# Will this change to a Trainium2 kernel pass its check?

The kernel runs 3 model parts in a row (bertl, olmo1, exaone) on the 8 cores of one Trainium2 chip. It is written with Tile and Bass and kept as a source tree under src/, which a build step joins into one file. The check builds it, runs it in the instruction-level simulator with the race detector on, and compares the outputs with a reference. The source before the change passes.

## The change

~~~diff
--- a/src/bertl/config.py
+++ b/src/bertl/config.py
@@ -5,4 +5,5 @@
 GROUPS = (("A", A), ("B", B))
 VECTORS = ("b_o", "b_down", "g_a", "b_a", "g_m", "b_m")
 SPREAD = VECTORS[2:]
+CHUNKS = {"A": ("A0", "A1"), "B": ("B0",)}
 
--- a/src/bertl/ffn.py
+++ b/src/bertl/ffn.py
@@ -1,21 +1,25 @@
-from src.bertl.config import A, B
+from src.bertl.config import A, B, CHUNKS
 from src.common.base import ACT, P
 from src.common.order import end
 def up(k, name):
     nc, t, g = k.nc, k.t, A if name == "A" else B
     made, done = k.pe[0], k.ac[0]
-    xg, hid, n = t[f"b_xg{name}"], t[f"b_hid{name}"], 8 * g.tok
+    hid, n, blocks = t[f"b_hid{name}"], 8 * g.tok, g.width // P
+    tiles = [[(q * blocks + b, f"b_xg{chunk}", (b % 2) * P + q * g.tok) for b in range(2 * i, 2 * i + 2) for q in range(g.parts)] for i, chunk in enumerate(CHUNKS[name])]
+    order = [(j, x) for x in tiles[0] for j in range(4)] if len(tiles) > 1 else []
+    order += [(j, x) for j in range(4) for x in tiles[-1]]
+    left = [8] * 4
     with k.section(f"b_up{name}") as ends:
-        for j in range(4):
-            bank = k.bank[j]
-            for kt in range(8):
-                q, b = divmod(kt, g.width // P)
-                at = b * P + q * g.tok
-                ins = nc.tensor.matmul(bank[:, 0:n], t["b_wup"][:, kt, j::4], xg[:, :, at : at + g.tok], start=kt == 0, stop=kt == 7)
-            made.up(ins)
-            nc.scalar.wait_ge(made.sem, j + 1)
-            done.up(nc.scalar.activation(hid[:, j, :], bank[:, 0:n], ACT.Gelu_apprx_tanh, bias=t["b_bup"][:, j : j + 1], scale=1.0))
-        end(ends, made, xg, t["b_wup"])
+        for i, (j, (kt, xg, at)) in enumerate(order):
+            ins = nc.tensor.matmul(k.bank[j][:, 0:n], t["b_wup"][:, kt, j::4], t[xg][:, :, at : at + g.tok], start=left[j] == 8, stop=left[j] == 1)
+            left[j] -= 1
+            if name == "A" and not i:
+                k.pe[1].up(ins)
+            if not left[j]:
+                made.up(ins)
+                nc.scalar.wait_ge(made.sem, j + 1)
+                done.up(nc.scalar.activation(hid[:, j, :], k.bank[j][:, 0:n], ACT.Gelu_apprx_tanh, bias=t["b_bup"][:, j : j + 1], scale=1.0))
+        end(ends, made, *(t[f"b_xg{chunk}"] for chunk in CHUNKS[name]), t["b_wup"])
         end(ends, done, hid, t["b_bup"], *k.bank[0:4])
 def down(k, name):
     nc, t, g = k.nc, k.t, A if name == "A" else B
--- a/src/bertl/out.py
+++ b/src/bertl/out.py
@@ -1,7 +1,7 @@
-from src.bertl.config import EPS, GROUPS, VECTORS
+from src.bertl.config import CHUNKS, EPS, GROUPS, VECTORS
 from src.common import rows, vectors
 from src.common.order import end
-BANKS = {"A": (0, 1, 2), "B": (3, 4, 5)}
+BANKS = {"A": (0, 1, 2, 7), "B": (3, 4, 5)}
 def project(k):
     nc, t, made = k.nc, k.t, k.pe[0]
     with k.section("b_project") as ends:
@@ -27,14 +27,17 @@
 def norm(k, name, g):
     nc, t = k.nc, k.t
     ve, pe = k.ve[3], k.pe[3]
-    bank, sbank, fbank = (k.bank[i] for i in BANKS[name])
+    bank, sbank, *flips = (k.bank[i] for i in BANKS[name])
     z, x1, tmp = (t[f"b_{n}{name}"] for n in ("z", "x1", "st"))
     with k.section(f"b_norm{name}") as ends:
         rowz = bank[:, 0 : g.width]
         mean, rstd = rows.stats(k, rowz, g, tmp[:], sbank, EPS)
         rows.apply(k, x1[:], rowz, mean, rstd, t[f"b_g_a{name}"][:], t[f"b_b_a{name}"][:], z[:])
-        rows.flip(k, t[f"b_x1t{name}"][:], x1[:], fbank, g.width)
-        end(ends, ve, z, x1, tmp, t[f"b_x1t{name}"], bank, sbank, fbank, t[f"b_g_a{name}"], t[f"b_b_a{name}"], t["eps5"])
+        outs = [t[f"b_x1t{n}"] for n in CHUNKS[name]]
+        rows.flip(k, outs, x1[:], flips, g.width)
+        for i, out in enumerate(reversed(outs)):
+            end(ends, ve, out, at=ve.n - i)
+        end(ends, ve, z, x1, tmp, bank, sbank, *flips, t[f"b_g_a{name}"], t[f"b_b_a{name}"], t["eps5"])
         end(ends, pe, t["ident"], t[g.mean])
         end(ends, k.po[2], t["half"])
 
--- a/src/bertl/plan.py
+++ b/src/bertl/plan.py
@@ -25,13 +25,13 @@
         size = g.width * 2
         rows += [
             (f"b_z{n}", (195 if a else 197) * KB, (P, g.width), F32, "b_out", "b_close"),
-            (f"b_xg{n}", (51 if a else 59) * KB, (P, 8, g.width), BF, "b_out", "b_down"),
             (f"b_hid{n}", (63 if a else 67) * KB, (P, 4, 8 * g.tok), BF, "b_up", "b_down"),
             (f"b_x1{n}", 93 * KB + (0 if a else 1024), (P, g.width), BF, "b_out", "b_close"),
-            (f"b_x1t{n}", 94 * KB + (512 if a else 1536), (P, g.width), BF, "b_out", "b_up"),
             (f"b_st{n}", 98 * KB + (0 if a else 64), (P, 12), F32, "b_out", "b_close"),
             (f"b_y0{n}", 204 * KB + (0 if a else 1024), (P, g.width), BF, "b_close", "o_out"),
         ]
+    for i, n in enumerate(("A0", "A1", "B0")):
+        rows += [(f"b_x1t{n}", 94 * KB + 512 * (i + 1), (P, 256), BF, "b_out", "b_up"), (f"b_xg{n}", (51 + 4 * i) * KB, (P, 8, 256), BF, "b_out", "b_down")]
     for i, (n, g) in enumerate(GROUPS):
         rows += [(f"b_yp{n}", (69 + 8 * i) * KB, (P, 8, 8 * g.tok), BF, "b_down", "b_close")]
         rows += [(f"b_yg{n}", (81 + 8 * i) * KB, (P, 8, 8 * g.tok), BF, "b_down", "b_close")]
--- a/src/common/rows.py
+++ b/src/common/rows.py
@@ -35,14 +35,16 @@
         ve.up(nc.vector.tensor_scalar(out, scratch, rstd, None, ALU.mult))
     else:
         ve.up(nc.vector.scalar_tensor_tensor(out, scratch, rstd, bias, ALU.mult, ALU.add))
-def flip(k, out, src, bank, width):
+def flip(k, outs, src, banks, width):
     nc, t, ve, pe = k.nc, k.t, k.ve[3], k.pe[3]
-    n = width // 128
-    to = bank[:].bitcast(src.dtype)
-    nc.tensor.wait_ge(ve.sem, ve.n)
-    for b in range(n):
-        ins = nc.tensor.transpose(to[:, b * 128 : b * 128 + 128], src[:, b * 128 : b * 128 + 128], t["ident"][:])
-    pe.up(ins)
-    nc.vector.wait_ge(pe.sem, pe.n)
-    ve.up(nc.vector.tensor_copy(out, to[:, 0 : n * 128]))
+    n = width // len(outs)
+    after(nc.tensor, ve)
+    for i, (out, bank) in enumerate(zip(outs, banks)):
+        to = bank[:].bitcast(src.dtype)
+        for at in range(0, n, 128):
+            ins = nc.tensor.transpose(to[:, at : at + 128], src[:, i * n + at : i * n + at + 128], t["ident"][:])
+        pe.up(ins)
+    for i, (out, bank) in enumerate(zip(outs, banks)):
+        nc.vector.wait_ge(pe.sem, pe.n - len(outs) + 1 + i)
+        ve.up(nc.vector.tensor_copy(out[:], bank[:].bitcast(src.dtype)[:, 0:n]))
 
--- a/src/exaone/attend.py
+++ b/src/exaone/attend.py
@@ -23,6 +23,8 @@
     best, total, new, inv = (sm[:, i : i + 1] for i in range(4))
     both, last = [k.bank[6], k.bank[7]], k.bank[4]
     with k.section("e_scores") as ends:
+        ac.up(nc.scalar.activation(t["junk"][:], t["half"][:], ACT.Exp))
+        end(ends, ac, t["junk"], t["half"])
         for b in range(B):
             for par in range(2):
                 e = slice(par * 64, par * 64 + 64)
--- a/src/olmo1/enter.py
+++ b/src/olmo1/enter.py
@@ -10,8 +10,9 @@
         mean, rstd = rows.stats(k, y[:], ENTRY, t["o_st0"][:], k.bank[2], EPS)
         after(nc.vector, k.po[2])
         ve.up(nc.vector.tensor_scalar(n0[:], y[:], mean, rstd, ALU.subtract, ALU.mult))
-        rows.flip(k, t["o_nt"][:], n0[:], k.bank[5], 512)
-        end(ends, ve, y, n0, t["o_nt"], t["o_st0"], k.bank[2], k.bank[5], t["eps6"])
+        rows.flip(k, [t["o_nt0"], t["o_nt1"]], n0[:], [k.bank[5], k.bank[6]], 512)
+        end(ends, ve, t["o_nt0"], at=ve.n - 1)
+        end(ends, ve, y, n0, t["o_nt1"], t["o_st0"], k.bank[2], k.bank[5], k.bank[6], t["eps6"])
         end(ends, pe, t["ident"], t["mean2"])
         end(ends, k.po[2], t["half"])
 def residual(k):
--- a/src/olmo1/ffn.py
+++ b/src/olmo1/ffn.py
@@ -1,31 +1,32 @@
 from src.common.base import ACT, ALU, P
 from src.common.order import after, end
+TILES = [[(4 * q + 2 * c + b, b * P + q * 32) for q in range(4) for b in range(2)] for c in range(2)]
+def step(k, name, n, j, bank, chunk, i):
+    kt, at = TILES[chunk][i]
+    w = k.t[f"o_w{n}{kt // 2}"][:, kt % 2, j * P : (j + 1) * P]
+    return k.nc.tensor.matmul(bank[:, 0:256], w, k.t[f"o_hg{name}{chunk}"][:, :, at : at + 32], start=not chunk and not i, stop=bool(chunk) and i == 7)
 def project(k, name, n, j, bank):
-    for kt in range(16):
-        q, b = divmod(kt, 4)
-        at = b * P + q * 32
-        ins = k.nc.tensor.matmul(bank[:, 0:256], k.t[f"o_w{n}{kt // 2}"][:, kt % 2, j * P : (j + 1) * P], k.t[f"o_hg{name}"][:, :, at : at + 32], start=kt == 0, stop=kt == 15)
+    for chunk in range(2):
+        for i in range(8):
+            ins = step(k, name, n, j, bank, chunk, i)
     return ins
-def several(k, name, n, blocks, banks, made):
-    first = None
-    for kt in range(16):
-        q, b = divmod(kt, 4)
-        at = b * P + q * 32
-        for j, bank in zip(blocks, banks):
-            ins = k.nc.tensor.matmul(bank[:, 0:256], k.t[f"o_w{n}{kt // 2}"][:, kt % 2, j * P : (j + 1) * P], k.t[f"o_hg{name}"][:, :, at : at + 32], start=kt == 0, stop=kt == 15)
-            first = first or ins
-            if kt == 15:
-                made.up(ins)
-    return first
 def gates_first(k, name):
     nc, t = k.nc, k.t
     made, acted, done = k.pe[0], k.ac[0], k.ve[0]
     with k.section(f"o_gates{name}") as ends:
-        k.pe[1].up(several(k, name, "g", range(4), k.bank[0:4], made))
+        for i in range(8):
+            for j in range(4):
+                ins = step(k, name, "g", j, k.bank[j], 0, i)
+                if not i and not j:
+                    k.pe[1].up(ins)
         for j in range(8):
             if j >= 4:
                 nc.tensor.wait_ge(acted.sem, j - 3)
                 made.up(project(k, name, "g", j, k.bank[j % 4]))
+            else:
+                for i in range(8):
+                    ins = step(k, name, "g", j, k.bank[j], 1, i)
+                made.up(ins)
             nc.scalar.wait_ge(made.sem, j + 1)
             acted.up(nc.scalar.activation(t["o_sgA"][:, j, :], k.bank[j % 4][:, 0:256], ACT.Silu))
         end(ends, made, *(t[f"o_wg{i}"] for i in range(8)))
@@ -35,13 +36,13 @@
             nc.vector.wait_ge(made.sem, j + 9)
             nc.vector.wait_ge(acted.sem, j + 1)
             done.up(nc.vector.tensor_tensor(t["o_hid"][:, j, :], k.bank[j % 4][:, 0:256], t["o_sgA"][:, j, :], ALU.mult))
-        end(ends, made, t[f"o_hg{name}"], *(t[f"o_wu{i}"] for i in range(8)))
+        end(ends, made, t[f"o_hg{name}0"], t[f"o_hg{name}1"], *(t[f"o_wu{i}"] for i in range(8)))
         end(ends, done, t["o_sgA"], t["o_hid"], *k.bank[0:4])
 def gate_up(k, name, lo, hi):
     nc, t = k.nc, k.t
     made = {"g": k.pe[0], "u": k.pe[1]}
     acted, done = k.ac[0], k.ve[0]
-    hg, hid, sg = t[f"o_hg{name}"], t["o_hid"], t["o_sg"]
+    hid, sg = t["o_hid"], t["o_sg"]
     with k.section(f"o_up{name}{lo}") as ends:
         used = set()
         for u in range(lo, hi):
@@ -62,7 +63,7 @@
                     after(nc.vector, acted)
                 done.up(nc.vector.tensor_tensor(hid[:, j, :], bank[:, 0:256], sg[:, j % 2, :], ALU.mult))
         last = made["gu"[(hi - 1) % 2]]
-        end(ends, last, hg)
+        end(ends, last, t[f"o_hg{name}0"], t[f"o_hg{name}1"])
         for n in {n for n, _ in used}:
             end(ends, made[n], *(t[f"o_w{n}{i}"] for i in range(8)))
             end(ends, acted if n == "g" else done, sg, *(k.bank[b] for m, b in used if m == n))
--- a/src/olmo1/loads.py
+++ b/src/olmo1/loads.py
@@ -12,11 +12,11 @@
 def output(k, lo, hi, gate=None):
     wo = k.ins["olmo1_w_o"]
     k.stream.feed(f"o_wo{lo}", [(k.t[f"o_wo{i}"], [(k.t[f"o_wo{i}"][:], wo[i * P : (i + 1) * P, :])]) for i in range(lo, hi)], gate=gate, piece=512)
-def hidden(k, n, lo, hi, gate=None, piece=2048):
+def hidden(k, n, which, gate=None, piece=2048):
     src = k.ins["olmo1_w_gate" if n == "g" else "olmo1_w_up"]
-    tiles = [k.t[f"o_w{n}{i}"] for i in range(lo, hi)]
-    parts = [[(x[:, j, :], src[(2 * i + j) * P : (2 * i + j + 1) * P, :]) for j in range(2)] for i, x in zip(range(lo, hi), tiles)]
-    k.stream.feed(f"o_w{n}{lo}", list(zip(tiles, parts)), gate=gate, piece=piece)
+    tiles = [k.t[f"o_w{n}{i}"] for i in which]
+    parts = [[(x[:, j, :], src[(2 * i + j) * P : (2 * i + j + 1) * P, :]) for j in range(2)] for i, x in zip(which, tiles)]
+    k.stream.feed(f"o_w{n}{which[0]}", list(zip(tiles, parts)), gate=gate, piece=piece)
 def gain(k):
     k.stream.feed("o_vec", [(k.t["o_vec"], [(k.t["o_vec"][:], k.ins["olmo1_g_m"][:].rearrange("(q c) -> q c", q=G.parts))])])
 def down(k, gate=None):
--- a/src/olmo1/out.py
+++ b/src/olmo1/out.py
@@ -1,7 +1,7 @@
 from src.common import rows, vectors
 from src.common.order import after, end
 from src.olmo1.config import EPS, G
-BANKS = {"A": (0, 1, 2), "B": (3, 4, 7)}
+BANKS = {"A": (0, 1, 2, 5), "B": (3, 4, 7, 6)}
 def project(k):
     nc, t, made = k.nc, k.t, k.pe[0]
     with k.section("o_project") as ends:
@@ -23,15 +23,16 @@
 def norm(k, name):
     nc, t = k.nc, k.t
     ve, pe, kept = k.ve[3], k.pe[3], k.ac[3]
-    bank, sbank, fbank = (k.bank[i] for i in BANKS[name])
+    bank, sbank, *flips = (k.bank[i] for i in BANKS[name])
     x1, h2, tmp = (t[f"o_{n}{name}"] for n in ("x1", "h2", "st"))
     with k.section(f"o_norm{name}") as ends:
         mean, rstd = rows.stats(k, bank[:], G, tmp[:], sbank, EPS)
         rows.apply(k, h2[:], bank[:], mean, rstd, t["o_gm"][:], None, t["o_u"][:])
         after(nc.scalar, ve)
         kept.up(nc.scalar.copy(x1[:], bank[:]))
-        rows.flip(k, t[f"o_ht{name}"][:], h2[:], fbank, 512)
-        end(ends, ve, h2, tmp, t[f"o_ht{name}"], sbank, fbank, t["o_u"], t["o_gm"], t["eps6"])
+        rows.flip(k, [t[f"o_ht{name}0"], t[f"o_ht{name}1"]], h2[:], flips, 512)
+        end(ends, ve, t[f"o_ht{name}0"], at=ve.n - 1)
+        end(ends, ve, h2, tmp, t[f"o_ht{name}1"], sbank, *flips, t["o_u"], t["o_gm"], t["eps6"])
         end(ends, kept, x1, bank)
         end(ends, pe, t["ident"], t["mean4"])
         end(ends, k.po[2], t["half"])
--- a/src/olmo1/plan.py
+++ b/src/olmo1/plan.py
@@ -1,14 +1,14 @@
 from src.common.arena import KB
 from src.common.base import BF, F32, P
 def table():
-    raw = (("q", 111, "b_up", "b_close"), ("k", 139, "b_up", "b_close"), ("v", 131, "b_close", "o_enter"))
+    raw = (("q", 119, "b_up", "b_close"), ("k", 139, "b_up", "b_close"), ("v", 131, "b_close", "o_enter"))
     rows = [(f"o_raw{n}", at * KB, (P, 16, 256), BF, first, last) for n, at, first, last in raw]
     rows += [("o_wf", 163 * KB, (P, 8, 768), BF, "b_out", "o_qkv"), ("o_fold", 127 * KB, (P, 4, 256), F32, "b_out", "o_enter")]
     rows += [(f"o_cs{i}", (179 + i) * KB, (P, 4, P), BF, "start", "b_flip") for i in range(2)]
     rows += [("vecs", 181 * KB, (48, P), BF, "start", "b_flip"), ("cols", 205 * KB + 512, (P, 48), F32, "b_flip", "end")]
     rows += [("o_cst", 193 * KB, (P, 2, 512), BF, "b_flip", "o_qkv")]
-    rows += [("o_n0", 96 * KB, (P, 512), BF, "b_close", "o_enter"), ("o_nt", 97 * KB, (P, 512), BF, "b_close", "o_enter")]
-    rows += [("o_ng", 175 * KB, (P, 8, 512), BF, "o_enter", "o_qkv")]
+    rows += [("o_n0", 96 * KB, (P, 512), BF, "b_close", "o_enter"), *((f"o_nt{i}", 97 * KB + 512 * i, (P, 256), BF, "b_close", "o_enter") for i in range(2))]
+    rows += [(f"o_ng{i}", (175 + 4 * i) * KB, (P, 8, 256), BF, "o_enter", "o_qkv") for i in range(2)]
     rows += [("o_rope", 183 * KB, (P, 4, 512), BF, "o_qkv", "o_qkv")]
     rows += [(f"o_{n}{h}", (187 + 2 * h + i) * KB, (P, 512), BF, "o_qkv", "o_attend") for h in range(2) for i, n in enumerate("qk")]
     rows += [("o_v", 191 * KB, (P, 4, 256), BF, "o_qkv", "o_attend")]
@@ -17,7 +17,7 @@
     rows += [("o_mix", 198 * KB, (P, 8, 2, 64), BF, "o_attend", "o_out"), ("o_got", 200 * KB, (P, 8, 2, 64), BF, "o_attend", "o_out")]
     rows += [("o_sm", 205 * KB + 704, (P, 2, 4), F32, "o_attend", "o_attend"), ("o_inv", 205 * KB + 736, (P, 4, 2), BF, "o_attend", "o_attend")]
     rows += [("o_st0", 205 * KB + 768, (P, 12), F32, "b_close", "o_enter")]
-    rows += [(f"o_wo{i}", (99 + 4 * i) * KB, (P, 2048), BF, "b_close" if i < 3 else "o_qkv", "o_out") for i in range(16)]
+    rows += [(f"o_wo{i}", (99 + 4 * i) * KB, (P, 2048), BF, "b_up" if i < 4 else "b_close" if i < 5 else "o_qkv", "o_out") for i in range(16)]
     rows += [(f"o_wg{i}", (35 + 4 * i) * KB, (P, 2, 1024), BF, "o_qkv", "o_upB") for i in range(8)]
     rows += [(f"o_wu{i}", (67 + 4 * i) * KB, (P, 2, 1024), BF, "o_ffnA", "o_upB") for i in range(8)]
     rows += [(f"o_wd{j}", (99 + 4 * j) * KB, (P, 2048), BF, "o_ffnA", "o_downB") for j in range(8)]
@@ -30,8 +30,8 @@
             (f"o_yd{n}", (202 + i) * KB, (P, 512), BF, "o_enter", "o_out"),
             (f"o_x1{n}", (167 + 2 * i) * KB, (P, 512), F32, "o_out", "o_close" + n),
             (f"o_h2{n}", (171 + i) * KB, (P, 512), BF, "o_out", "o_out"),
-            (f"o_ht{n}", (173 + i) * KB, (P, 512), BF, "o_out", "o_ffnA"),
-            (f"o_hg{n}", (176 + 8 * i) * KB, (P, 8, 512), BF, "o_out", "o_ffnA" if n == "A" else "o_upB"),
+            *((f"o_ht{n}{c}", (173 + i) * KB + 512 * c, (P, 256), BF, "o_out", "o_ffnA") for c in range(2)),
+            *((f"o_hg{n}{c}", (176 + 8 * i + 4 * c) * KB, (P, 8, 256), BF, "o_out", "o_ffnA" if n == "A" else "o_upB") for c in range(2)),
             (f"o_st{n}", 205 * KB + 832 + 64 * i, (P, 12), F32, "o_out", "o_out"),
         ]
     rows += [("o_y1A", 164 * KB, (P, 512), BF, "o_closeA", "end"), ("o_allA", 51 * KB, (P, 8, 512), BF, "e_out", "end")]
--- a/src/olmo1/qkv.py
+++ b/src/olmo1/qkv.py
@@ -7,39 +7,43 @@
     made, swapped, valued, _ = k.pe
     raw, out_v = k.ac[0], k.ac[1]
     first, turned = k.ve[0], k.ve[1]
-    ng, wf, cst = t["o_ng"], t["o_wf"], t["o_cst"]
+    wf, cst = t["o_wf"], t["o_cst"]
     rope = t["o_rope"]
     qbank, sbank, vbank = [k.bank[i] for i in (0, 1, 4, 5)], [k.bank[i] for i in (6, 7)], [k.bank[i] for i in (2, 3)]
     with k.section("o_qkv") as ends:
-        def project(u):
+        def tiles(chunk):
+            return [(4 * q + 2 * chunk + b, b * 128 + q * 64) for b in range(2) for q in range(2)]
+        def project(u, chunk):
             h, n = TURNED[u]
             col = (0 if n == "q" else 256) + 128 * h
-            for kt in range(8):
-                q, b = divmod(kt, 4)
-                at = b * 128 + q * 64
-                ins = nc.tensor.matmul(qbank[u][:], wf[:, kt, col : col + 128], ng[:, :, at : at + 64], start=kt == 0, stop=kt == 7)
-            made.up(ins)
-        def values(i):
+            for i, (kt, at) in enumerate(tiles(chunk)):
+                ins = nc.tensor.matmul(qbank[u][:], wf[:, kt, col : col + 128], t[f"o_ng{chunk}"][:, :, at : at + 64], start=not chunk and not i, stop=bool(chunk) and i == 3)
+            return ins
+        def values(i, chunk):
             for r in range(4):
                 part = slice(r % 2 * 64, r % 2 * 64 + 64)
-                for kt in range(8):
-                    q, b = divmod(kt, 4)
-                    at = b * 128 + q * 64
-                    ins = nc.tensor.matmul(vbank[i][part, r // 2 * 256 : r // 2 * 256 + 256], ng[:, 4 * i + r, at : at + 64], wf[:, kt, 512:768], start=kt == 0, stop=kt == 7)
-            valued.up(ins)
+                for j, (kt, at) in enumerate(tiles(chunk)):
+                    first = not chunk and not j and r < 2
+                    ins = nc.tensor.matmul(vbank[i][part, r // 2 * 256 : r // 2 * 256 + 256], t[f"o_ng{chunk}"][:, 4 * i + r, at : at + 64], wf[:, kt, 512:768], start=first, stop=bool(chunk) and j == 3, skip_group_check=True)
+            return ins
         def swap(u):
             nc.tensor.wait_ge(raw.sem, u + 1)
             if u >= 2:
                 nc.tensor.wait_ge(turned.sem, u - 1)
             swapped.up(nc.tensor.matmul(sbank[u % 2][:], t["swap"][:], rope[:, u % 2, :], start=True, stop=True))
-        project(0)
-        project(1)
-        values(0)
+        k.pe[3].up(project(0, 0))
+        for u in range(1, 4):
+            project(u, 0)
+        for i in range(2):
+            values(i, 0)
+        made.up(project(0, 1))
+        made.up(project(1, 1))
+        valued.up(values(0, 1))
         swap(0)
         swap(1)
-        values(1)
-        project(2)
-        project(3)
+        valued.up(values(1, 1))
+        made.up(project(2, 1))
+        made.up(project(3, 1))
         swap(2)
         swap(3)
         k.ac[2].up(nc.scalar.activation(t["junk"][:], t["half"][:], ACT.Exp))
@@ -63,8 +67,7 @@
             k.ve[2].up(second)
             nc.vector.wait_ge(k.ve[2].sem, u + 1)
             turned.up(nc.vector.tensor_tensor(t[f"o_{n}{h}"][:], rope[:, 2, :], rope[:, 3, :], ALU.add))
-        end(ends, swapped, ng, wf, t["swap"])
-        end(ends, valued, ng, wf)
+        end(ends, swapped, t["o_ng0"], t["o_ng1"], wf, t["swap"])
         end(ends, raw, *qbank)
         end(ends, out_v, t["o_v"], *vbank)
         end(ends, turned, rope, cst, *sbank, *(t[f"o_{n}{h}"] for h, n in TURNED))
--- a/src/schedule.py
+++ b/src/schedule.py
@@ -1,6 +1,6 @@
 from src.bertl import attend as b_attend, close as b_close, ffn as b_ffn, flip as b_flip, loads as b_loads, out as b_out
 from src.bertl import plan as b_plan
-from src.bertl.config import GROUPS
+from src.bertl.config import CHUNKS, GROUPS
 from src.common import consts
 from src.common.base import BF
 from src.common.exchange import gather, meeting, scatter
@@ -36,14 +36,15 @@
         scatter(m, 0, t["b_got"][:], t["b_mix"][:])
     b_out.spread(k, ("g_a", "b_a"))
     b_out.project(k)
-    with meeting(k, [t["b_xgA"], t["b_xgB"]]) as m:
+    with meeting(k, [t[f"b_xg{c}"] for c in ("A0", "A1", "B0")]) as m:
         for i, (n, g) in enumerate(GROUPS):
             b_out.norm(k, n, g)
-            gather(m, i, t[f"b_xg{n}"][:], t[f"b_x1t{n}"][:])
+            for j, c in enumerate(CHUNKS[n]):
+                gather(m, 2 * i + j, t[f"b_xg{c}"][:], t[f"b_x1t{c}"][:])
     b_out.spread(k, ("g_m", "b_m"))
     bridge(k, 7, 16)
-    o_loads.projections(k, "qk", gate=(k.pe[0], 1))
-    e_loads.past(k, "k")
+    o_loads.projections(k, "qk", gate=(k.pe[1], 1))
+    o_loads.output(k, 0, 4)
     b_ffn.up(k, "A")
     with meeting(k, [t["b_ygA"], t["b_ygB"]]) as m:
         for i, n in enumerate("AB"):
@@ -53,11 +54,12 @@
             scatter(m, i, t[f"b_yg{n}"][:], t[f"b_yp{n}"][:])
             o_fold.run(k, "qk"[i])
     o_loads.projections(k, "v", gate=(k.pe[1], 1))
-    o_loads.output(k, 0, 3)
+    o_loads.output(k, 4, 5)
     b_close.run(k, "A")
-    with meeting(k, [t["o_ng"]]) as m:
+    with meeting(k, [t["o_ng0"], t["o_ng1"]]) as m:
         o_enter.run(k)
-        gather(m, 0, t["o_ng"][:], t["o_nt"][:])
+        for c in range(2):
+            gather(m, c, t[f"o_ng{c}"][:], t[f"o_nt{c}"][:])
     b_close.run(k, "B")
     o_enter.residual(k)
     o_fold.run(k, "v")
@@ -65,8 +67,8 @@
 def olmo1(k):
     t = k.t
     o_loads.gain(k)
-    o_loads.output(k, 3, 16, gate=(k.pe[0], 1))
-    o_loads.hidden(k, "g", 0, 4, piece=512)
+    o_loads.output(k, 5, 16, gate=(k.pe[3], 1))
+    o_loads.hidden(k, "g", (0, 2, 4, 6), piece=512)
     o_qkv.run(k)
     y0 = {n: k.nc.dram_tensor(f"y0{n}", [8, 128, g.width], BF) for n, g in GROUPS}
     with meeting(k, list(y0.values()), "first0") as m:
@@ -77,15 +79,17 @@
         scatter(m, 0, t["o_got"][:].rearrange("p r h c -> p r (h c)"), t["o_mix"][:].rearrange("p s h c -> p s (h c)"))
     o_out.spread(k)
     bridge(k, 7, 12)
+    e_loads.past(k, "k", gate=(k.pe[1], 1))
     o_out.project(k)
-    with meeting(k, [t["o_hgA"], t["o_hgB"]]) as m:
+    with meeting(k, [t[f"o_hg{n}{c}"] for n in "AB" for c in range(2)]) as m:
         for i, n in enumerate("AB"):
             o_out.norm(k, n)
-            gather(m, i, t[f"o_hg{n}"][:], t[f"o_ht{n}"][:])
+            for c in range(2):
+                gather(m, 2 * i + c, t[f"o_hg{n}{c}"][:], t[f"o_ht{n}{c}"][:])
     e_keys.run(k)
     bridge(k, 5, 6)
-    o_loads.hidden(k, "g", 4, 8, gate=(k.pe[1], 1))
-    o_loads.hidden(k, "u", 0, 8)
+    o_loads.hidden(k, "g", (1, 3, 5, 7), gate=(k.pe[1], 1))
+    o_loads.hidden(k, "u", range(8))
     o_loads.down(k)
     e_loads.queries(k)
     o_ffn.gates_first(k, "A")
@@ -101,11 +105,10 @@
         k.stores.put(k.outs[0][at : at + g.tok, col], own[part, :])
         rest = k.outs[0][at + g.tok : at + 8 * g.tok, col].rearrange("(r i) c -> r i c", i=g.tok)
         k.stores.put(rest, others[1:8, part, :])
-def send_rows(k, half=None):
+def send_rows(k, m, i, half=None):
     name, part = ("o_allA", slice(0, 128)) if half is None else (f"o_allB{half}", slice(64 * half, 64 * half + 64))
     to, src = k.t[name], o_close.target(k, "A" if half is None else "B", half)
-    with meeting(k, [to], "first_" + name) as m:
-        to_first(k, m, 0, to[:], lambda r: [(to[part, r, :], src[part, :])])
+    to_first(k, m, i, to[:], lambda r: [(to[part, r, :], src[part, :])])
 def store_rows(k, name, quarters):
     for q in quarters:
         part = slice(32 * q, 32 * q + 32)
@@ -118,7 +121,7 @@
 def group_b(k):
     t = k.t
     e_loads.small(k)
-    o_ffn.gate_up(k, "B", 0, 2)
+    o_ffn.gate_up(k, "B", 0, 4)
     o_close.run(k, "A", 0)
     o_close.run(k, "A", 1)
     with meeting(k, [t["e_xg"]], "e") as m:
@@ -126,48 +129,49 @@
         gather(m, 0, t["e_xg"][:], t["e_xs"][:])
     e_loads.past(k, "v", gate=(k.pe[0], 1))
     e_loads.tiles(k, "e_wo", "exaone_w_o")
-    o_ffn.gate_up(k, "B", 2, 5)
+    o_ffn.gate_up(k, "B", 4, 7)
     e_qkv.run(k)
-    o_ffn.gate_up(k, "B", 5, 8)
+    o_ffn.gate_up(k, "B", 7, 10)
     e_attend.turn(k)
-    o_ffn.gate_up(k, "B", 8, 9)
     e_attend.scores(k)
     e_loads.tiles(k, "e_wg", "exaone_w_gate")
     e_loads.up(k, 0, 3)
-    o_ffn.gate_up(k, "B", 9, 12)
+    o_ffn.gate_up(k, "B", 10, 14)
     e_attend.flip(k)
     e_attend.mix(k)
     e_loads.up(k, 3, 4)
-    o_ffn.gate_up(k, "B", 12, 13)
     with meeting(k, [t["e_parts0"]], "e") as m:
         e_out.partial(k, "a", "e_wo", 2, "e_mT")
         gather(m, 0, t["e_parts0"][:], t["e_part"][:])
-    o_ffn.gate_up(k, "B", 13, 16)
-    send_rows(k)
+    o_ffn.gate_up(k, "B", 14, 16)
+    with meeting(k, [t["o_allA"]], "first_A") as m:
+        send_rows(k, m, 0)
     e_loads.tiles(k, "e_wd", "exaone_w_down", gate=(k.pe[3], 1))
     store_rows(k, "A", range(4))
-    e_out.total(k, "a", "e_parts0")
-    o_ffn.down(k, "B", 0, 2)
-    e_out.add_norm(k, "a", 16)
     with meeting(k, [t["o_yg0"]]) as m:
-        o_ffn.down(k, "B", 2, 6)
-        e_ffn.run(k)
-        o_ffn.down(k, "B", 6, 8)
+        o_ffn.down(k, "B", 0, 3)
+        e_out.total(k, "a", "e_parts0")
+        o_ffn.down(k, "B", 3, 5)
+        e_out.add_norm(k, "a", 16)
+        o_ffn.down(k, "B", 5, 8)
         scatter(m, 0, t["o_yg0"][:], t["o_yp0"][:])
+    e_ffn.run(k)
+    o_ffn.down(k, "B", 8, 10)
     with meeting(k, [t["e_parts1"]], "e") as m:
         e_out.partial(k, "m", "e_wd", 4, "e_hid")
         gather(m, 0, t["e_parts1"][:], t["e_part"][:])
     with meeting(k, [t["o_yg1"]]) as m:
-        o_ffn.down(k, "B", 8, 12)
+        o_ffn.down(k, "B", 10, 14)
         o_close.run(k, "B", 0)
-        o_ffn.down(k, "B", 12, 16)
+        o_ffn.down(k, "B", 14, 16)
         scatter(m, 0, t["o_yg1"][:], t["o_yp1"][:])
-    send_rows(k, 0)
-    store_rows(k, "B", (0, 1))
-    e_out.total(k, "m", "e_parts1")
-    e_out.add_norm(k, "m", 32)
-    o_close.run(k, "B", 1)
-    send_rows(k, 1)
+    with meeting(k, [t["o_allB0"], t["o_allB1"]], "first_B") as m:
+        send_rows(k, m, 0, 0)
+        store_rows(k, "B", (0, 1))
+        e_out.total(k, "m", "e_parts1")
+        e_out.add_norm(k, "m", 32)
+        o_close.run(k, "B", 1)
+        send_rows(k, m, 1, 1)
     e_close.run(k)
     k.stores.put(k.outs[2][:, :], t["e_row"][:].rearrange("i h p c -> i (h p c)"))
     store_rows(k, "B", (2, 3))
~~~

## Review

The diff splits the gather tiles into chunks, moves weight loads and changes further arena rows (o_rawq and o_wo0 to o_wo4). The first question is how src/schedule.py orders sections, meetings and loads around these changes.

~~~text
$ cat -n src/schedule.py | sed -n '1,80p'
1	from src.bertl import attend as b_attend, close as b_close, ffn as b_ffn, flip as b_flip, loads as b_loads, out as b_out
2	from src.bertl import plan as b_plan
3	from src.bertl.config import GROUPS
4	from src.common import consts
5	from src.common.base import BF
6	from src.common.exchange import gather, meeting, scatter
7	from src.common.first import Stores, to_first
8	from src.common.warm import bridge
9	from src.exaone import attend as e_attend, close as e_close, ffn as e_ffn, keys as e_keys, loads as e_loads, out as e_out
10	from src.exaone import plan as e_plan, qkv as e_qkv
11	from src.olmo1 import attend as o_attend, close as o_close, enter as o_enter, ffn as o_ffn, fold as o_fold, loads as o_loads, out as o_out
12	from src.olmo1 import plan as o_plan, qkv as o_qkv, tables as o_tables
13	LIFE = ["start", "b_flip", "b_qkv", "b_attend", "b_out", "b_up", "b_down", "b_close", "o_enter", "o_qkv", "o_attend", "o_out", "e_keys"]
14	LIFE += ["o_ffnA", "o_closeA", "e_qkv", "e_attend", "e_flip", "e_mix", "o_upB", "e_out", "e_norm", "e_ffn", "o_downB", "o_closeB", "e_close", "end"]
15	def place(k, arena):
16	    for table in (consts.table("start", "end"), b_plan.table(), o_plan.table(), e_plan.table()):
17	        arena.place(table, LIFE)
18	def run(k):
19	    k.stores = Stores(k)
20	    bertl(k)
21	    olmo1(k)
22	    group_b(k)
23	def bertl(k):
24	    t = k.t
25	    b_loads.first(k)
26	    consts.make(k.nc, t)
27	    b_loads.vectors(k)
28	    o_loads.first(k)
29	    b_loads.second(k, gate=(k.pe[2], 2))
30	    bridge(k, 7, 14)
31	    b_flip.run(k)
32	    b_attend.run(k)
33	    o_tables.run(k)
34	    bridge(k, 7, 10)
35	    with meeting(k, [t["b_got"]]) as m:
36	        scatter(m, 0, t["b_got"][:], t["b_mix"][:])
37	    b_out.spread(k, ("g_a", "b_a"))
38	    b_out.project(k)
39	    with meeting(k, [t["b_xgA"], t["b_xgB"]]) as m:
40	        for i, (n, g) in enumerate(GROUPS):
41	            b_out.norm(k, n, g)
42	            gather(m, i, t[f"b_xg{n}"][:], t[f"b_x1t{n}"][:])
43	    b_out.spread(k, ("g_m", "b_m"))
44	    bridge(k, 7, 16)
45	    o_loads.projections(k, "qk", gate=(k.pe[0], 1))
46	    e_loads.past(k, "k")
47	    b_ffn.up(k, "A")
48	    with meeting(k, [t["b_ygA"], t["b_ygB"]]) as m:
49	        for i, n in enumerate("AB"):
50	            if i:
51	                b_ffn.up(k, n)
52	            b_ffn.down(k, n)
53	            scatter(m, i, t[f"b_yg{n}"][:], t[f"b_yp{n}"][:])
54	            o_fold.run(k, "qk"[i])
55	    o_loads.projections(k, "v", gate=(k.pe[1], 1))
56	    o_loads.output(k, 0, 3)
57	    b_close.run(k, "A")
58	    with meeting(k, [t["o_ng"]]) as m:
59	        o_enter.run(k)
60	        gather(m, 0, t["o_ng"][:], t["o_nt"][:])
61	    b_close.run(k, "B")
62	    o_enter.residual(k)
63	    o_fold.run(k, "v")
64	    bridge(k, 7, 16)
65	def olmo1(k):
66	    t = k.t
67	    o_loads.gain(k)
68	    o_loads.output(k, 3, 16, gate=(k.pe[0], 1))
69	    o_loads.hidden(k, "g", 0, 4, piece=512)
70	    o_qkv.run(k)
71	    y0 = {n: k.nc.dram_tensor(f"y0{n}", [8, 128, g.width], BF) for n, g in GROUPS}
72	    with meeting(k, list(y0.values()), "first0") as m:
73	        for i, n in enumerate("AB"):
74	            to_first(k, m, i, y0[n][:, :, :], lambda r: [(y0[n][r, :, :], t[f"b_y0{n}"][:])])
75	    o_attend.run(k)
76	    with meeting(k, [t["o_got"]]) as m:
77	        scatter(m, 0, t["o_got"][:].rearrange("p r h c -> p r (h c)"), t["o_mix"][:].rearrange("p s h c -> p s (h c)"))
78	    o_out.spread(k)
79	    bridge(k, 7, 12)
80	    o_out.project(k)
~~~

Lines 39 to 80 show one meeting for b_xg and one for o_ng, with norm B after the gather of A. BANKS for bertl A now includes bank 7, which bridge(k, 7, 16) also uses. The question is how meeting and gather use counts and slots.

~~~text
$ cat -n src/common/exchange.py | sed -n '1,80p'
1	from contextlib import contextmanager
2	from src.common.base import GROUP
3	@contextmanager
4	def meeting(k, recvs, stream=None):
5	    with k.tc.collective(replica_groups=GROUP, shared_outs=[r[:] for r in recvs], sems=len(recvs), stream=stream) as cc:
6	        yield cc
7	def scatter(cc, i, recv, send):
8	    n = cc.remote_dma_broadcast_einops(recv, send, remote_sem=cc.sems[i], rearrange="R p S f -> S p R f")
9	    cc.wait_inc(cc.sems[i], n, acquire=[recv])
10	def gather(cc, i, recv, send):
11	    n = cc.remote_dma_broadcast_einops(recv, send, remote_sem=cc.sems[i], repeat="R p f -> S p R f")
12	    cc.wait_inc(cc.sems[i], n, acquire=[recv])
13	def gather_dram(cc, i, recv, send):
14	    n = cc.remote_dma_broadcast_einops(recv, send, remote_sem=cc.sems[i], repeat="R p f -> S R p f")
15	    cc.wait_inc(cc.sems[i], n, acquire=[recv])
~~~

The question is what the shared order, base, first, stream and warm files contain for section, end, after, the counts and bridge.

~~~text
$ grep -rnE '^(class|def|    def|        self\.)|limit|MAX|sem_|wait_ge|range\(' src/common
src/common/first.py:4:def to_first(k, cc, i, recv, sends):
src/common/first.py:13:            masks = [get_cc_xor_peer_info(arm.logical ^ r, r).peer_dma_mask for r in range(1, CORES)]
src/common/first.py:16:class Stores:
src/common/first.py:17:    def __init__(self, k):
src/common/first.py:18:        self.k, self.pid = k, k.nc.sync.partition_id()
src/common/first.py:19:    def put(self, out, src):
src/common/first.py:20:        self.k.nc.sync.dma_start(out=out, in_=src, cond=self.pid == 0)
src/common/warm.py:3:def fill(k, bank, n):
src/common/warm.py:5:    for _ in range(n):
src/common/warm.py:8:def bridge(k, bank, n):
src/common/base.py:9:GROUP = [list(range(CORES))]
src/common/arena.py:4:class Arena:
src/common/arena.py:5:    def __init__(self, k, stack):
src/common/arena.py:6:        self.k, nc = k, k.nc
src/common/arena.py:8:        self.base, self.placed = nc.sbuf_base - SIZE, []
src/common/arena.py:9:        k.bank = [nc.alloc_psum_tensor(f"bank{i}", [P, 512], F32) for i in range(8)]
src/common/arena.py:10:    def place(self, table, life):
src/common/arena.py:19:def _product(shape):
src/common/stream.py:2:class Stream:
src/common/stream.py:3:    def __init__(self, k):
src/common/stream.py:4:        self.k, self.i = k, 0
src/common/stream.py:5:        self.sems = [k.tc.alloc_semaphore(f"load{i}") for i in range(RING)]
src/common/stream.py:6:    def feed(self, name, loads, queue=None, gate=None, piece=65536):
src/common/stream.py:9:        for i in range(0, len(loads), RING):
src/common/stream.py:13:                    queue.wait_ge(gate[0].sem, gate[0].past + gate[0].n + gate[1])
src/common/order.py:2:class Count:
src/common/order.py:3:    def __init__(self, tc, name):
src/common/order.py:4:        self.sem, self.n, self.past = tc.alloc_semaphore(name), 0, 0
src/common/order.py:5:    def up(self, ins, by=1):
src/common/order.py:7:        self.n += by
src/common/order.py:9:class Kit:
src/common/order.py:10:    def __init__(self, tc, ins, outs):
src/common/order.py:11:        self.tc, self.nc, self.ins, self.outs = tc, tc.nc, ins, outs
src/common/order.py:13:            setattr(self, name, [Count(tc, f"{name}{i}") for i in range(n)])
src/common/order.py:14:        self.counts = [*self.pe, *self.ac, *self.ve, *self.po]
src/common/order.py:15:        self.t = {}
src/common/order.py:17:    def section(self, name):
src/common/order.py:28:def end(ends, count, *tensors, at=None):
src/common/order.py:30:def after(engine, count):
src/common/order.py:31:    engine.wait_ge(count.sem, count.n)
(90 lines in all)
~~~

The exchange file showed that each gather uses its own meeting semaphore and acquires recv. The grep showed that stream.py line 13 waits at past plus n plus gate[1]. The question is how sections reset counts and what end registers with its at argument.

~~~text
$ cat -n src/common/order.py | sed -n '1,45p'
1	from contextlib import contextmanager
2	class Count:
3	    def __init__(self, tc, name):
4	        self.sem, self.n, self.past = tc.alloc_semaphore(name), 0, 0
5	    def up(self, ins, by=1):
6	        ins.then_inc(self.sem, by)
7	        self.n += by
8	        return self.n
9	class Kit:
10	    def __init__(self, tc, ins, outs):
11	        self.tc, self.nc, self.ins, self.outs = tc, tc.nc, ins, outs
12	        for name, n in (("pe", 4), ("ac", 4), ("ve", 5), ("po", 3)):
13	            setattr(self, name, [Count(tc, f"{name}{i}") for i in range(n)])
14	        self.counts = [*self.pe, *self.ac, *self.ve, *self.po]
15	        self.t = {}
16	    @contextmanager
17	    def section(self, name):
18	        for c in self.counts:
19	            c.past, c.n = c.past + c.n, 0
20	        ends, done = [], {}
21	        with self.tc.tile_critical(name=name, done=done):
22	            yield ends
23	            for c in self.counts:
24	                if c.n:
25	                    done[c.sem, c.n] = []
26	            for c, n, tensors in ends:
27	                done.setdefault((c.sem, n), []).extend(x[:] for x in tensors)
28	def end(ends, count, *tensors, at=None):
29	    ends.append((count, count.n if at is None else at, tensors))
30	def after(engine, count):
31	    engine.wait_ge(count.sem, count.n)
~~~

The diff changes the gates and the feed order of several loads. The question here is how the ring of load semaphores and the queue order work in stream.py, so that a blocked queue or a shared count can be recognised.

~~~text
$ cat -n src/common/stream.py | sed -n '1,40p'
1	RING = 24
2	class Stream:
3	    def __init__(self, k):
4	        self.k, self.i = k, 0
5	        self.sems = [k.tc.alloc_semaphore(f"load{i}") for i in range(RING)]
6	    def feed(self, name, loads, queue=None, gate=None, piece=65536):
7	        nc = self.k.nc
8	        queue = queue or nc.sync
9	        for i in range(0, len(loads), RING):
10	            done = {}
11	            with self.k.tc.tile_critical(name=f"{name}{i}", done=done):
12	                if gate and not i:
13	                    queue.wait_ge(gate[0].sem, gate[0].past + gate[0].n + gate[1])
14	                for tensor, parts in loads[i : i + RING]:
15	                    sem = self.sems[self.i % RING]
16	                    self.i += 1
17	                    for dst, src in parts:
18	                        queue.dma_start(out=dst, in_=src, max_dma_last_dim=piece).then_inc(sem, 16)
19	                    done[sem, 16 * len(parts)] = [tensor[:]]
~~~

The diff moves o_rawq to 119 KB and o_wo3 and o_wo4 to earlier lives. The question is which rows of the exaone plan, with their offsets and lives, lie in the same bytes.

~~~text
$ grep -rnE KB src/exaone/plan.py
1:from src.common.arena import KB
4:    rows = [(f"e_kp{i}", (19 + 4 * i) * KB, (P, 4, 8, 64), BF, "b_up", "e_keys") for i in range(4)]
5:    rows += [(f"e_kT{i}", (3 + 4 * i) * KB, (P, 4, 512), BF, "e_keys", "e_attend") for i in range(4)]
6:    rows += [(f"e_vp{i}", (19 + 4 * i) * KB, (P, 4, 8, 64), BF, "o_ffnA", "e_mix") for i in range(4)]
7:    rows += [("e_w", 151 * KB, (P, 16, 384), BF, "o_ffnA", "e_qkv"), ("e_wo", 192 * KB, (P, 2, 2048), BF, "o_ffnA", "e_out")]
8:    rows += [("e_wg", 3 * KB, (P, 16, 512), BF, "e_flip", "e_ffn"), *((f"e_wu{i}", (151 + 4 * i if i < 3 else 19) * KB, (P, 4, 512), BF, "e_attend" if i < 3 else "o_upB", "e_ffn") for i in range(4))]
9:    rows += [("e_wd", 35 * KB, (P, 4, 2048), BF, "e_out", "e_close"), ("e_row", 67 * KB, (16, 2, P, 8), BF, "e_close", "e_close")]
10:    rows += [("e_xs", 166 * KB, (P, 256), BF, "o_closeA", "e_qkv"), ("e_xg", 176 * KB, (P, 8, 256), BF, "o_closeA", "e_qkv")]
11:    rows += [("e_gqk", 171 * KB, (16, 5, 64), BF, "o_closeA", "e_qkv"), ("e_cs", 171 * KB + 640, (16, 2, 32), BF, "o_closeA", "e_qkv")]
12:    rows += [("e_q", 180 * KB, (16, 5, 64), F32, "e_qkv", "e_qkv"), ("e_sq", 181 * KB + 256, (16, 5, 64), F32, "e_qkv", "e_qkv")]
13:    rows += [("e_qd", 182 * KB + 512, (16, 5, 2, 64), BF, "e_qkv", "e_attend"), ("e_rs", 166 * KB + 512, (16, 8), F32, "e_qkv", "e_qkv")]
14:    rows += [("e_vn", 166 * KB + 544, (16, 64), BF, "e_qkv", "e_mix"), ("e_qT", 205 * KB, (P, 5, 16), BF, "e_attend", "e_attend")]
15:    rows += [("e_qb", 200 * KB, (P, 16, 16, 4), BF, "e_attend", "e_attend"), ("e_p", 202 * KB, (64, 2, 4, P), BF, "e_attend", "e_flip")]
16:    rows += [("e_pT", 204 * KB, (P, 8, 64), BF, "e_flip", "e_mix"), ("e_sm", 166 * KB + 672, (64, 8), F32, "e_attend", "e_attend")]
17:    rows += [("e_pnm", 166 * KB + 704, (64, 16), BF, "e_attend", "e_flip"), ("e_pn", 166 * KB + 736, (16, 64), BF, "e_flip", "e_mix")]
18:    rows += [("e_mT", 166 * KB + 864, (P, 2, 16), BF, "e_mix", "e_out")]
19:    rows += [("e_x1", 172 * KB, (P, 256), F32, "e_qkv", "e_close"), ("e_x1h", 173 * KB, (P, 256), BF, "e_norm", "e_close")]
20:    rows += [("e_part", 173 * KB + 512, (P, 256), BF, "e_out", "e_close"), ("e_sq2", 174 * KB, (P, 256), F32, "e_out", "e_close")]
21:    rows += [("e_t", 175 * KB, (P, 256), F32, "e_out", "e_close"), ("e_ss", 205 * KB + 160, (P, 2, 16), F32, "e_out", "e_close")]
22:    rows += [("e_parts0", 176 * KB, (P, 8, 256), BF, "e_out", "e_norm"), ("e_parts1", 180 * KB, (P, 8, 256), BF, "e_ffn", "e_close")]
23:    rows += [("e_sg", 171 * KB + 768, (P, 4, 16), BF, "e_ffn", "e_ffn"), ("e_hid", 171 * KB + 896, (P, 4, 16), BF, "e_ffn", "e_ffn")]
~~~

On the bertl side the question is which rows of src/bertl/plan.py lie between 51 and 67 KB, 93 and 99 KB, and 99 and 127 KB, and until which phase.

~~~text
$ cat -n src/bertl/plan.py | sed -n '1,50p'
1	from src.bertl.config import GROUPS, SPREAD
2	from src.common.arena import KB
3	from src.common.base import BF, F32, P
4	def table():
5	    rows = [(f"b_x{i}", (99 + 2 * i) * KB, (P, 1024), BF, "start", "b_flip") for i in range(6)]
6	    rows += [(f"b_xt{b}", (111 + 6 * b) * KB, (P, 8, 384), BF, "b_flip", "b_attend") for b in range(2)]
7	    rows += [(f"b_w{n}", (123 + 2 * i) * KB, (P, 8, P), BF, "start", "b_attend") for i, n in enumerate("qkv")]
8	    for b in range(2):
9	        rows += [(f"b_{n}t{b}", 129 * KB + 768 * (2 * i + b), (P, 384), BF, "b_qkv", "b_attend") for i, n in enumerate("qk")]
10	        rows += [(f"b_v{b}", 132 * KB + 768 * b, (P, 3, P), BF, "b_qkv", "b_attend")]
11	        rows += [(f"b_r{b}", 145 * KB + 512 + 768 * b, (P, 384), BF, "b_attend", "b_attend")]
12	        rows += [(f"b_pT{b}", 136 * KB + 512 + 4608 * b, (P, 2, 3, 384), BF, "b_attend", "b_attend")]
13	    rows += [("b_p", 133 * KB + 512, (P, 2, 2, 384), BF, "b_attend", "b_attend"), ("b_sm", 192 * KB + 512, (P, 2, 4), F32, "b_attend", "b_attend"), ("b_inv", 192 * KB + 544, (P, 6, 2), BF, "b_attend", "b_attend")]
14	    rows += [(f"b_wo{i}", (147 + 4 * i) * KB, (P, 2, 1024), BF, "start", "b_out") for i in range(4)]
15	    for i, n in enumerate(SPREAD):
16	        rows += [(f"b_{n}A", (183 + i) * KB, (P, 512), BF, "b_attend", "b_close"), (f"b_{n}B", 187 * KB + 512 * i, (P, 256), BF, "b_attend", "b_close")]
17	    rows += [("b_vecA", 3 * KB, (2, 6, 512), BF, "start", "b_close"), ("b_vecB", 9 * KB, (4, 6, 256), BF, "start", "b_close")]
18	    rows += [("b_xo", 189 * KB, (96, 1024), BF, "start", "b_out")]
19	    rows += [(f"b_b{n}", 192 * KB + 32 * i, (P, 4 if n == "up" else 1), F32, "start", "b_down") for i, n in enumerate(("q", "k", "up"))]
20	    rows += [("b_bv", 192 * KB + 256, (P, P), BF, "start", "b_attend")]
21	    rows += [("b_mix", 199 * KB + 512, (P, 8, 96), BF, "b_attend", "b_out"), ("b_got", 201 * KB, (P, 8, 96), BF, "b_attend", "b_out")]
22	    rows += [("b_wup", 35 * KB, (P, 8, 512), BF, "start", "b_down"), ("b_wdn", 43 * KB, (P, 4, 1024), BF, "start", "b_down")]
23	    for n, g in GROUPS:
24	        a = n == "A"
25	        size = g.width * 2
26	        rows += [
27	            (f"b_z{n}", (195 if a else 197) * KB, (P, g.width), F32, "b_out", "b_close"),
28	            (f"b_xg{n}", (51 if a else 59) * KB, (P, 8, g.width), BF, "b_out", "b_down"),
29	            (f"b_hid{n}", (63 if a else 67) * KB, (P, 4, 8 * g.tok), BF, "b_up", "b_down"),
30	            (f"b_x1{n}", 93 * KB + (0 if a else 1024), (P, g.width), BF, "b_out", "b_close"),
31	            (f"b_x1t{n}", 94 * KB + (512 if a else 1536), (P, g.width), BF, "b_out", "b_up"),
32	            (f"b_st{n}", 98 * KB + (0 if a else 64), (P, 12), F32, "b_out", "b_close"),
33	            (f"b_y0{n}", 204 * KB + (0 if a else 1024), (P, g.width), BF, "b_close", "o_out"),
34	        ]
35	    for i, (n, g) in enumerate(GROUPS):
36	        rows += [(f"b_yp{n}", (69 + 8 * i) * KB, (P, 8, 8 * g.tok), BF, "b_down", "b_close")]
37	        rows += [(f"b_yg{n}", (81 + 8 * i) * KB, (P, 8, 8 * g.tok), BF, "b_down", "b_close")]
38	    return rows
~~~

The plans read so far show b_x1t, b_xg and o_rawq apart from the other rows in bytes or in life: b_xt1, b_wq and b_wk share bytes with o_rawq but end at b_attend; stream.py shows that a load goes on the sync queue unless another queue is passed, so a gated load holds back the later ones on its own queue. Open hazards: the gates on pe[1] and pe[3], the extra ac increment in e_scores, the partial start flags in values, o_allB1 declared early. The question is who increments the pe counts.

~~~text
$ grep -rnE 'k\.pe\b|made\[|def (past|bridge)' src
src/olmo1/tables.py:5:    pe, ve = k.pe[0], k.ve[0]
src/olmo1/close.py:7:    pe, ve = k.pe[3], k.ve[3]
src/olmo1/enter.py:7:    ve, pe = k.ve[3], k.pe[3]
src/olmo1/ffn.py:22:    made, acted, done = k.pe[0], k.ac[0], k.ve[0]
src/olmo1/ffn.py:24:        k.pe[1].up(several(k, name, "g", range(4), k.bank[0:4], made))
src/olmo1/ffn.py:42:    made = {"g": k.pe[0], "u": k.pe[1]}
src/olmo1/ffn.py:52:            made[n].up(project(k, name, n, j, bank))
src/olmo1/ffn.py:55:                after(nc.scalar, made["g"])
src/olmo1/ffn.py:60:                after(nc.vector, made["u"])
src/olmo1/ffn.py:64:        last = made["gu"[(hi - 1) % 2]]
src/olmo1/ffn.py:67:            end(ends, made[n], *(t[f"o_w{n}{i}"] for i in range(8)))
src/olmo1/ffn.py:73:    made, by_ve, by_ac = k.pe[2], k.ve[1], k.ac[1]
src/olmo1/attend.py:11:    mixed, kept, scaled = k.pe[2], k.ac[1], k.ve[3]
src/olmo1/qkv.py:7:    made, swapped, valued, _ = k.pe
src/olmo1/out.py:6:    nc, t, made = k.nc, k.t, k.pe[0]
src/olmo1/out.py:17:                    k.pe[1].up(ins)
src/olmo1/out.py:25:    ve, pe, kept = k.ve[3], k.pe[3], k.ac[3]
src/bertl/flip.py:11:    flipped, by_ve, by_ac = k.pe[0], k.ve[0], k.ac[0]
src/bertl/close.py:7:    ve, pe = k.ve[3], k.pe[3]
src/bertl/close.py:21:                    k.pe[1].up(ins)
src/bertl/ffn.py:6:    made, done = k.pe[0], k.ac[0]
src/bertl/ffn.py:22:    made, by_ve, by_ac = k.pe[1], k.ve[0], k.ac[1]
src/bertl/attend.py:19:    made, mixed = k.pe[2:4]
src/bertl/out.py:6:    nc, t, made = k.nc, k.t, k.pe[0]
src/bertl/out.py:20:                    k.pe[1].up(ins)
src/bertl/out.py:29:    ve, pe = k.ve[3], k.pe[3]
src/schedule.py:29:    b_loads.second(k, gate=(k.pe[2], 2))
src/schedule.py:45:    o_loads.projections(k, "qk", gate=(k.pe[0], 1))
src/schedule.py:55:    o_loads.projections(k, "v", gate=(k.pe[1], 1))
src/schedule.py:68:    o_loads.output(k, 3, 16, gate=(k.pe[0], 1))
src/schedule.py:87:    o_loads.hidden(k, "g", 4, 8, gate=(k.pe[1], 1))
src/schedule.py:127:    e_loads.past(k, "v", gate=(k.pe[0], 1))
src/schedule.py:147:    e_loads.tiles(k, "e_wd", "exaone_w_down", gate=(k.pe[3], 1))
src/common/warm.py:8:def bridge(k, bank, n):
src/common/warm.py:10:        k.pe[2].up(fill(k, k.bank[bank], n))
src/common/warm.py:11:        end(ends, k.pe[2], k.bank[bank], k.t["zero"])
src/common/rows.py:13:    nc, t, ve, pe, po = k.nc, k.t, k.ve[3], k.pe[3], k.po[2]
src/common/rows.py:39:    nc, t, ve, pe = k.nc, k.t, k.ve[3], k.pe[3]
src/common/vectors.py:7:    nc, made, done = k.nc, k.pe[2], k.ac[2]
src/common/softmax.py:5:        self.scored, self.flipped = k.pe[0:2]
(53 lines in all)
~~~

The diff raises the ac count once at the start of e_scores. The question is whether the waits on that count in src/exaone/attend.py use numbers that now come one increment too early.

~~~text
$ cat -n src/exaone/attend.py | sed -n '15,84p'
15	        after(nc.vector, ve)
16	        ve.up(nc.vector.tensor_tensor(qb[:], t["eye16"][:].unsqueeze(3).to_broadcast([P, B, B, 4]), qT[:, 0:4, :].rearrange("p g b -> p b g").unsqueeze(1).to_broadcast([P, B, B, 4]), ALU.mult))
17	        end(ends, pe, t["e_qd"], t["ident"])
18	        end(ends, ve, qT, qb, t["eye16"], k.bank[5])
19	def scores(k):
20	    nc, t = k.nc, k.t
21	    pe, ve, ac = k.pe[3], k.ve[3], k.ac[3]
22	    qT, qb, p, sm = t["e_qT"], t["e_qb"], t["e_p"], t["e_sm"]
23	    best, total, new, inv = (sm[:, i : i + 1] for i in range(4))
24	    both, last = [k.bank[6], k.bank[7]], k.bank[4]
25	    with k.section("e_scores") as ends:
26	        for b in range(B):
27	            for par in range(2):
28	                e = slice(par * 64, par * 64 + 64)
29	                nc.tensor.matmul(both[par][0:64, :], qb[e, b, :, :].rearrange("p b g -> p (b g)"), t[f"e_kT{b // 4}"][e, b % 4, :], start=b == 0, stop=b == B - 1)
30	        for b in range(B):
31	            ins = nc.tensor.matmul(last[0:64, 0:1], qb[0:64, b, :, :].rearrange("p b g -> p (b g)"), qT[0:64, 4, b : b + 1], start=b == 0, stop=b == B - 1)
32	        pe.up(ins)
33	        after(nc.vector, pe)
34	        ve.up(nc.vector.tensor_reduce(best, both[0][0:64, :], X, ALU.max))
35	        ve.up(nc.vector.tensor_reduce(inv, both[1][0:64, :], X, ALU.max))
36	        after(nc.vector, ve)
37	        ve.up(nc.vector.tensor_tensor(best, best, inv, ALU.max))
38	        after(nc.vector, ve)
39	        ve.up(nc.vector.tensor_tensor(best, best, last[0:64, 0:1], ALU.max))
40	        after(nc.vector, ve)
41	        ve.up(nc.vector.tensor_scalar(best, best, -0.125, None, ALU.mult))
42	        after(nc.scalar, ve)
43	        for par in range(2):
44	            ac.up(nc.scalar.activation(p[:, par, :, :].rearrange("p c s -> p (c s)"), both[par][0:64, :], ACT.Exp, bias=best, scale=0.125, accum_out=sm[:, 4 + par : 5 + par]))
45	        ac.up(nc.scalar.activation(new, last[0:64, 0:1], ACT.Exp, bias=best, scale=0.125))
46	        after(nc.vector, ac)
47	        ve.up(nc.vector.tensor_tensor(total, sm[:, 4:5], sm[:, 5:6], ALU.add))
48	        after(nc.vector, ve)
49	        ve.up(nc.vector.tensor_tensor(total, total, new, ALU.add))
50	        after(nc.vector, ve)
51	        ve.up(nc.vector.reciprocal(inv, total))
52	        after(nc.vector, ve)
53	        ve.up(nc.vector.tensor_scalar(p[:], p[:], inv, None, ALU.mult))
54	        ve.up(nc.vector.tensor_tensor(new, new, inv, ALU.mult))
55	        after(nc.vector, ve)
56	        ve.up(nc.vector.tensor_scalar(t["e_pnm"][:], t["own16"][:], new, None, ALU.mult))
57	        end(ends, pe, qb, qT, *(t[f"e_kT{i}"] for i in range(4)))
58	        end(ends, ac, *both, last)
59	        end(ends, ve, p, sm, t["e_pnm"], t["own16"], last)
60	def flip(k):
61	    nc, t = k.nc, k.t
62	    pe, ve = k.pe[3], k.ve[3]
63	    with k.section("e_flip") as ends:
64	        past, new = k.bank[5][:].bitcast(BF), k.bank[4][:].bitcast(BF)
65	        for c in range(8):
66	            ins = nc.tensor.transpose(past[:, c * 64 : (c + 1) * 64], t["e_p"][:, c % 2, c // 2, :], t["ident"][0:64, 0:64])
67	        ins = nc.tensor.transpose(new[0:B, 0:64], t["e_pnm"][:], t["ident"][0:64, 0:64])
68	        pe.up(ins)
69	        after(nc.vector, pe)
70	        ve.up(nc.vector.tensor_copy(t["e_pT"][:], past[:, 0:512].rearrange("p (c g) -> p c g", c=8)))
71	        ve.up(nc.vector.tensor_copy(t["e_pn"][:], new[0:B, 0:64]))
72	        end(ends, pe, t["e_p"], t["e_pnm"], t["ident"])
73	        end(ends, ve, t["e_pT"], t["e_pn"], k.bank[4], k.bank[5])
74	def mix(k):
75	    nc, t = k.nc, k.t
76	    pe, ve = k.pe[3], k.ve[3]
77	    bank = k.bank[4]
78	    with k.section("e_mix") as ends:
79	        nc.tensor.matmul(bank[0:64, 0:64], t["e_vn"][:], t["e_pn"][:], start=True, stop=False, skip_group_check=True)
80	        for b in range(B):
81	            for c in range(8):
82	                ins = nc.tensor.matmul(bank[0:64, 4 * b : 4 * b + 4], t[f"e_vp{b // 4}"][:, b % 4, c, :], t["e_pT"][:, c, 4 * b : 4 * b + 4], start=False, stop=b == B - 1 and c == 7, skip_group_check=True)
83	        pe.up(ins)
84	        after(nc.vector, pe)
~~~

The o_allB1 tile is now declared when the first_B meeting opens, before e_out.total of m and the second o_close of B. The question is where src/olmo1/plan.py places o_allB, o_yg, o_yp and the neighbours, and until when they live.

~~~text
$ grep -rnE KB src/olmo1/plan.py
1:from src.common.arena import KB
5:    rows = [(f"o_raw{n}", at * KB, (P, 16, 256), BF, first, last) for n, at, first, last in raw]
6:    rows += [("o_wf", 163 * KB, (P, 8, 768), BF, "b_out", "o_qkv"), ("o_fold", 127 * KB, (P, 4, 256), F32, "b_out", "o_enter")]
7:    rows += [(f"o_cs{i}", (179 + i) * KB, (P, 4, P), BF, "start", "b_flip") for i in range(2)]
8:    rows += [("vecs", 181 * KB, (48, P), BF, "start", "b_flip"), ("cols", 205 * KB + 512, (P, 48), F32, "b_flip", "end")]
9:    rows += [("o_cst", 193 * KB, (P, 2, 512), BF, "b_flip", "o_qkv")]
10:    rows += [("o_n0", 96 * KB, (P, 512), BF, "b_close", "o_enter"), ("o_nt", 97 * KB, (P, 512), BF, "b_close", "o_enter")]
11:    rows += [("o_ng", 175 * KB, (P, 8, 512), BF, "o_enter", "o_qkv")]
12:    rows += [("o_rope", 183 * KB, (P, 4, 512), BF, "o_qkv", "o_qkv")]
13:    rows += [(f"o_{n}{h}", (187 + 2 * h + i) * KB, (P, 512), BF, "o_qkv", "o_attend") for h in range(2) for i, n in enumerate("qk")]
14:    rows += [("o_v", 191 * KB, (P, 4, 256), BF, "o_qkv", "o_attend")]
15:    rows += [("o_p", 183 * KB, (P, 2, 2, 512), BF, "o_attend", "o_attend"), ("o_pT", 163 * KB, (P, 2, 2, 512), BF, "o_attend", "o_attend")]
16:    rows += [(f"o_r{h}", (195 + h) * KB, (P, 512), BF, "o_attend", "o_attend") for h in range(2)]
17:    rows += [("o_mix", 198 * KB, (P, 8, 2, 64), BF, "o_attend", "o_out"), ("o_got", 200 * KB, (P, 8, 2, 64), BF, "o_attend", "o_out")]
18:    rows += [("o_sm", 205 * KB + 704, (P, 2, 4), F32, "o_attend", "o_attend"), ("o_inv", 205 * KB + 736, (P, 4, 2), BF, "o_attend", "o_attend")]
19:    rows += [("o_st0", 205 * KB + 768, (P, 12), F32, "b_close", "o_enter")]
20:    rows += [(f"o_wo{i}", (99 + 4 * i) * KB, (P, 2048), BF, "b_close" if i < 3 else "o_qkv", "o_out") for i in range(16)]
21:    rows += [(f"o_wg{i}", (35 + 4 * i) * KB, (P, 2, 1024), BF, "o_qkv", "o_upB") for i in range(8)]
22:    rows += [(f"o_wu{i}", (67 + 4 * i) * KB, (P, 2, 1024), BF, "o_ffnA", "o_upB") for i in range(8)]
23:    rows += [(f"o_wd{j}", (99 + 4 * j) * KB, (P, 2048), BF, "o_ffnA", "o_downB") for j in range(8)]
24:    rows += [("o_gm", 175 * KB, (P, 512), BF, "o_attend", "o_out"), ("o_vec", 197 * KB, (4, 512), BF, "o_qkv", "o_out"), ("o_hid", 131 * KB, (P, 8, 256), BF, "o_ffnA", "o_downB")]
25:    rows += [("o_u", 195 * KB, (P, 512), F32, "o_out", "o_out")]
26:    rows += [("o_sgA", 163 * KB, (P, 8, 256), BF, "o_ffnA", "o_ffnA")]
27:    rows += [("o_sg", 163 * KB, (P, 2, 256), BF, "o_closeA", "o_upB")]
30:            (f"o_yd{n}", (202 + i) * KB, (P, 512), BF, "o_enter", "o_out"),
31:            (f"o_x1{n}", (167 + 2 * i) * KB, (P, 512), F32, "o_out", "o_close" + n),
32:            (f"o_h2{n}", (171 + i) * KB, (P, 512), BF, "o_out", "o_out"),
33:            (f"o_ht{n}", (173 + i) * KB, (P, 512), BF, "o_out", "o_ffnA"),
34:            (f"o_hg{n}", (176 + 8 * i) * KB, (P, 8, 512), BF, "o_out", "o_ffnA" if n == "A" else "o_upB"),
35:            (f"o_st{n}", 205 * KB + 832 + 64 * i, (P, 12), F32, "o_out", "o_out"),
37:    rows += [("o_y1A", 164 * KB, (P, 512), BF, "o_closeA", "end"), ("o_allA", 51 * KB, (P, 8, 512), BF, "e_out", "end")]
39:        rows += [(f"o_allB{i}", (59 + 16 * i) * KB, (P, 8, 512), BF, "e_out", "end")]
40:        rows += [(f"o_yp{i}", (135 + 4 * i) * KB, (P, 8, 256), BF, "o_ffnA", "o_closeB"), (f"o_yg{i}", (143 + 4 * i) * KB, (P, 8, 256), BF, "o_ffnA", "o_closeB")]
~~~

Line 17 of src/olmo1/out.py raises pe[1] in its project, so the past k gate has its increment; waits in attend.py use the current ac.n; o_allB1 lies at 75 KB, apart from o_yg1. The question is which banks gate_up cycles through, and how it guards reuse with four steps in a section.

~~~text
$ cat -n src/olmo1/ffn.py | sed -n '38,95p'
38	        end(ends, made, t[f"o_hg{name}"], *(t[f"o_wu{i}"] for i in range(8)))
39	        end(ends, done, t["o_sgA"], t["o_hid"], *k.bank[0:4])
40	def gate_up(k, name, lo, hi):
41	    nc, t = k.nc, k.t
42	    made = {"g": k.pe[0], "u": k.pe[1]}
43	    acted, done = k.ac[0], k.ve[0]
44	    hg, hid, sg = t[f"o_hg{name}"], t["o_hid"], t["o_sg"]
45	    with k.section(f"o_up{name}{lo}") as ends:
46	        used = set()
47	        for u in range(lo, hi):
48	            j, n = u // 2, "gu"[u % 2]
49	            bank, free = k.bank[u % 4], (acted, done)[u % 2]
50	            if u - 4 >= lo:
51	                nc.tensor.wait_ge(free.sem, free.n - 1)
52	            made[n].up(project(k, name, n, j, bank))
53	            used.add((n, u % 4))
54	            if n == "g":
55	                after(nc.scalar, made["g"])
56	                if u - 3 >= lo:
57	                    nc.scalar.wait_ge(done.sem, done.n - 1)
58	                acted.up(nc.scalar.activation(sg[:, j % 2, :], bank[:, 0:256], ACT.Silu))
59	            else:
60	                after(nc.vector, made["u"])
61	                if u > lo:
62	                    after(nc.vector, acted)
63	                done.up(nc.vector.tensor_tensor(hid[:, j, :], bank[:, 0:256], sg[:, j % 2, :], ALU.mult))
64	        last = made["gu"[(hi - 1) % 2]]
65	        end(ends, last, hg)
66	        for n in {n for n, _ in used}:
67	            end(ends, made[n], *(t[f"o_w{n}{i}"] for i in range(8)))
68	            end(ends, acted if n == "g" else done, sg, *(k.bank[b] for m, b in used if m == n))
69	        if done.n:
70	            end(ends, done, hid)
71	def down(k, name, lo, hi):
72	    nc, t = k.nc, k.t
73	    made, by_ve, by_ac = k.pe[2], k.ve[1], k.ac[1]
74	    hid, out = t["o_hid"], t[f"o_yp{lo // 8}"]
75	    to = out[:].rearrange("p s (b c) -> p s b c", c=32)
76	    with k.section(f"o_down{name}{lo}") as ends:
77	        for i, c in enumerate(range(lo, hi)):
78	            bank = k.bank[i % 4]
79	            if i >= 4:
80	                nc.tensor.wait_ge(*((by_ve if i % 2 else by_ac).sem, (i - 4) // 2 + 1))
81	            for j in range(8):
82	                ins = nc.tensor.matmul(bank[:, 0:256], t[f"o_wd{j}"][:, c * P : (c + 1) * P], hid[:, j, :], start=j == 0, stop=j == 7)
83	            made.up(ins)
84	            src = bank[:, 0:256].rearrange("p (s c) -> p s c", s=8)
85	            if i % 2:
86	                nc.vector.wait_ge(made.sem, i + 1)
87	                by_ve.up(nc.vector.tensor_copy(to[:, :, c % 8, :], src))
88	            else:
89	                nc.scalar.wait_ge(made.sem, i + 1)
90	                by_ac.up(nc.scalar.copy(to[:, :, c % 8, :], src))
91	        end(ends, made, hid, *(t[f"o_wd{j}"] for j in range(8)))
92	        n = min(hi - lo, 4)
93	        if n > 1:
94	            end(ends, by_ve, out, *(k.bank[i] for i in range(1, n, 2)))
95	        end(ends, by_ac, out, *(k.bank[i] for i in range(0, n, 2)))
~~~

In values the blocks r of 2 and 3 write columns 256 to 511 with no start flag of their own. The question is what the docs say the start flag marks: the written bytes or the whole zero region.

~~~text
$ grep -rnE 'zero.region|pending.zero|pending_zero|start=True|skip_group_check|start flag|`start`' docs
(library or docs, not printed)
~~~

The docs showed that a start flag clears the written bits of a whole 2 KiB bank over the quadrants written, so the shared start in values is sound. Lines 49 to 51 of src/olmo1/ffn.py give four banks, enough for four steps. Open: reading o_allB0 inside its meeting, and code not read in src/common/rows.py and src/olmo1/qkv.py. Does the check pass?

## Verdict

1. The change splits gathered tiles into chunks, moves loads and regroups sections and meetings.
2. Memory: o_rawq takes 119 to 127 KB, next to o_fold at 127 KB. o_wo0 to o_wo3 take 99 to 115 KB and o_wo4 ends at 119 KB. b_x and b_xt there end at b_flip and b_attend. The b_xg chunks are 4 KB each from 51 KB, up to b_hidA at 63 KB.
3. Gates: stream.py line 13 waits for the next increment. src/olmo1/out.py line 17 gives pe[1] before e_keys; the changed b_up gives pe[1], and o_qkv gives pe[3]. No cycle was found on the sync queue.
4. PSUM: in values the start of r = 0 and r = 1 clears the bits for both column halves, so r = 2 and r = 3 overwrite first and then add, as 02-psum.md states. Chunked groups elsewhere have a bank each.
5. gate_up: sections of up to four steps use four distinct banks; lines 50 to 57 need no reuse wait for them, and end covers sg and the banks.
6. e_scores: the extra ac increment is harmless, since line 46 waits for the current count.
7. The last swap follows the last project and value matmuls on the tensor engine, so its end covers o_ng and wf.
8. Heaviest, still open: store_rows reads o_allB0 inside first_B. wait_inc acquires the tile first, and o_allB1 at 75 KB is apart from o_yg1 at 147 KB, so it likely holds. The import of after in rows.py is also unread.

Forecast: passes.

## The check

~~~text
tile_stack_bertl_olmo1_exaone.py: 41 modules, 1629 lines
Relative error of output 0 in the simulator: 3.507e-03
Relative error of output 1 in the simulator: 6.203e-03
Relative error of output 2 in the simulator: 9.229e-03
1 passed
~~~

## What the pass rests on

The check passed, with relative errors of 3.507e-03, 6.203e-03 and 9.229e-03. The candidate for the weightiest choice is the start flag that values shares between column halves of one bank. The question is how src/olmo1/qkv.py now writes that flag and who reads the value banks.

~~~text
$ cat -n src/olmo1/qkv.py | sed -n '1,76p'
1	from src.common.base import ACT, ALU
2	from src.common.order import end
3	from src.olmo1.config import SCALE
4	TURNED = ((0, "q"), (0, "k"), (1, "q"), (1, "k"))
5	def run(k):
6	    nc, t = k.nc, k.t
7	    made, swapped, valued, _ = k.pe
8	    raw, out_v = k.ac[0], k.ac[1]
9	    first, turned = k.ve[0], k.ve[1]
10	    wf, cst = t["o_wf"], t["o_cst"]
11	    rope = t["o_rope"]
12	    qbank, sbank, vbank = [k.bank[i] for i in (0, 1, 4, 5)], [k.bank[i] for i in (6, 7)], [k.bank[i] for i in (2, 3)]
13	    with k.section("o_qkv") as ends:
14	        def tiles(chunk):
15	            return [(4 * q + 2 * chunk + b, b * 128 + q * 64) for b in range(2) for q in range(2)]
16	        def project(u, chunk):
17	            h, n = TURNED[u]
18	            col = (0 if n == "q" else 256) + 128 * h
19	            for i, (kt, at) in enumerate(tiles(chunk)):
20	                ins = nc.tensor.matmul(qbank[u][:], wf[:, kt, col : col + 128], t[f"o_ng{chunk}"][:, :, at : at + 64], start=not chunk and not i, stop=bool(chunk) and i == 3)
21	            return ins
22	        def values(i, chunk):
23	            for r in range(4):
24	                part = slice(r % 2 * 64, r % 2 * 64 + 64)
25	                for j, (kt, at) in enumerate(tiles(chunk)):
26	                    first = not chunk and not j and r < 2
27	                    ins = nc.tensor.matmul(vbank[i][part, r // 2 * 256 : r // 2 * 256 + 256], t[f"o_ng{chunk}"][:, 4 * i + r, at : at + 64], wf[:, kt, 512:768], start=first, stop=bool(chunk) and j == 3, skip_group_check=True)
28	            return ins
29	        def swap(u):
30	            nc.tensor.wait_ge(raw.sem, u + 1)
31	            if u >= 2:
32	                nc.tensor.wait_ge(turned.sem, u - 1)
33	            swapped.up(nc.tensor.matmul(sbank[u % 2][:], t["swap"][:], rope[:, u % 2, :], start=True, stop=True))
34	        k.pe[3].up(project(0, 0))
35	        for u in range(1, 4):
36	            project(u, 0)
37	        for i in range(2):
38	            values(i, 0)
39	        made.up(project(0, 1))
40	        made.up(project(1, 1))
41	        valued.up(values(0, 1))
42	        swap(0)
43	        swap(1)
44	        valued.up(values(1, 1))
45	        made.up(project(2, 1))
46	        made.up(project(3, 1))
47	        swap(2)
48	        swap(3)
49	        k.ac[2].up(nc.scalar.activation(t["junk"][:], t["half"][:], ACT.Exp))
50	        end(ends, k.ac[2], t["junk"], t["half"])
51	        for u, (h, n) in enumerate(TURNED):
52	            nc.scalar.wait_ge(made.sem, u + 1)
53	            if u >= 2:
54	                nc.scalar.wait_ge(swapped.sem, u - 1)
55	                nc.scalar.wait_ge(first.sem, u - 1)
56	            raw.up(nc.scalar.activation(rope[:, u % 2, :], qbank[u][:], ACT.Copy, scale=SCALE if n == "q" else 1.0))
57	            if u % 2:
58	                nc.scalar.wait_ge(valued.sem, u // 2 + 1)
59	                out_v.up(nc.scalar.copy(t["o_v"][:, u - 1 : u + 1, :], vbank[u // 2][:].rearrange("p (t c) -> p t c", t=2)))
60	        for u, (h, n) in enumerate(TURNED):
61	            nc.vector.wait_ge(raw.sem, u + 1)
62	            if u:
63	                nc.vector.wait_ge(turned.sem, u)
64	            first.up(nc.vector.tensor_tensor(rope[:, 2, :], rope[:, u % 2, :], cst[:, 0, :], ALU.mult))
65	            nc.vector.wait_ge(swapped.sem, u + 1)
66	            second = nc.vector.tensor_tensor(rope[:, 3, :], sbank[u % 2][:], cst[:, 1, :], ALU.mult)
67	            k.ve[2].up(second)
68	            nc.vector.wait_ge(k.ve[2].sem, u + 1)
69	            turned.up(nc.vector.tensor_tensor(t[f"o_{n}{h}"][:], rope[:, 2, :], rope[:, 3, :], ALU.add))
70	        end(ends, swapped, t["o_ng0"], t["o_ng1"], wf, t["swap"])
71	        end(ends, raw, *qbank)
72	        end(ends, out_v, t["o_v"], *vbank)
73	        end(ends, turned, rope, cst, *sbank, *(t[f"o_{n}{h}"] for h, n in TURNED))
74	        for u, (h, n) in enumerate(TURNED):
75	            end(ends, turned, t[f"o_{n}{h}"], at=u + 1)
~~~

Lines 23 to 27 and 36 to 44 show each value bank filled in two passes, with start set for r = 0 and r = 1 of chunk 0 and the group check skipped. Lines 57 to 59 copy both halves of the bank to o_v. Does the comparison fail once every r sets start in chunk 0?

The condition r < 2 on line 26 of src/olmo1/qkv.py keeps one start per bank and quadrants in chunk 0. Without it, r = 2 and r = 3 start again and clear the written bits of the whole bank in their quadrants, including columns 0 to 255 that hold the open sums of r = 0 and r = 1. The first chunk 1 matmul there then overwrites instead of adding, so half of the values in o_v lose their chunk 0 terms. The group check is skipped, so the numbers alone should fail.

~~~diff
--- a/src/olmo1/qkv.py
+++ b/src/olmo1/qkv.py
@@ -23,7 +23,7 @@
             for r in range(4):
                 part = slice(r % 2 * 64, r % 2 * 64 + 64)
                 for j, (kt, at) in enumerate(tiles(chunk)):
-                    first = not chunk and not j and r < 2
+                    first = not chunk and not j
                     ins = nc.tensor.matmul(vbank[i][part, r // 2 * 256 : r // 2 * 256 + 256], t[f"o_ng{chunk}"][:, 4 * i + r, at : at + 64], wf[:, kt, 512:768], start=first, stop=bool(chunk) and j == 3, skip_group_check=True)
             return ins
         def swap(u):
~~~

The build should succeed and the run should end without a race or deadlock. The comparison should fail with wrong values in output 0, whose relative error should rise far above 3.507e-03, while output 1 and output 2 likely stay unchanged or also grow if fed from it.

~~~text
tile_stack_bertl_olmo1_exaone.py: 41 modules, 1629 lines
Relative error of output 0 in the simulator: 3.507e-03
Relative error of output 1 in the simulator: 4.027e-01
Relative error of output 2 in the simulator: 7.025e-01
E   AssertionError: relative error 4.027093e-01 > 2e-2 in output 1
E   assert 0.402709333047222 < 0.02
1 failed
~~~

## Why

In values of src/olmo1/qkv.py each value bank (2 and 3) is filled in two chunk passes, and start is set only on the first chunk 0 matmul of r = 0 and of r = 1. docs/trainium-docs/memories/02-psum.md says that on TRN2 start=True clears has_written bits, not data, over the 2 KiB bank and the quadrants written. With a start for r = 2 and r = 3 too, the open sums of r = 0 and r = 1 lost their bits, and their first chunk 1 matmul overwrote them: output 1 rose to 4.027e-01 and the check failed. The runs do not isolate the gates, arena moves or meetings.

In o_qkv, the value sums held where no other start reached their bank and quadrants between first and last matmul, and the check failed where one did.

Read before the verdict: src/schedule.py:1-80, src/common/exchange.py:1-80, src/common/order.py:1-45, src/common/stream.py:1-40, src/bertl/plan.py:1-50, src/exaone/attend.py:15-84, src/olmo1/ffn.py:38-95.
